# Will this change to a Trainium2 kernel pass its check?

The kernel runs 3 model parts in a row (wan, longf, mobilellm) on the 8 cores of one Trainium2 chip. It is written with Tile and Bass and kept as a source tree under src/, which a build step joins into one file. The check builds it, runs it in the instruction-level simulator with the race detector on, and compares the outputs with a reference. The source before the change passes.

## The change

~~~diff
--- a/src/wan/ffn.py
+++ b/src/wan/ffn.py
@@ -8,11 +8,9 @@
 from src.wan.config import D, EPS, FF_OWN, KT, T, UP_TILES
 from src.wan.mod import mod
 ACC, UP = (0, 1, 2, 3, 4, 5, 6, 7), (4, 5, 6, 7, 0, 1, 2)
-def norm(ctx, t, xb):
+def norm(ctx, xb, cen):
     nc, a = ctx.nc, ctx.arena
     mean, rstd, sq = (a.next(n) for n in ("mean", "rstd", "sq2"))
-    h = a["h2T"]
-    cen = h[:, t]
     ps = ctx.banks.take((3,), (128, 128), F32)
     column_sums(ctx, ps[:], [xb[:, k, :] for k in range(KT)])
     yield
@@ -33,8 +31,8 @@
         for k in range(4 * c, 4 * c + 4):
             nc.vector.tensor_scalar(cen[:, k, :], cen[:, k, :], a["mod_plus"][:, 1, k:k + 1], mod(ctx, 3, k), op0=ALU.mult, op1=ALU.add)
         yield
-def up(ctx, t):
-    nc, vec, hid, h = ctx.nc, ctx.vecs["wan"], ctx.arena["hid"], ctx.arena["h2T"]
+def up(ctx, t, h):
+    nc, vec, hid = ctx.nc, ctx.vecs["wan"], ctx.arena["hid"]
     for c in range(6):
         n, units = min(384, FF_OWN - 384 * c), []
         w = ctx.stream.get(f"w_up.{c}", shape=(12, n))
@@ -42,7 +40,7 @@
             at, size, bank = 128 * (m % 3), min(128, FF_OWN - 128 * m), ctx.banks.take(UP, (128, 128), F32)
             keep = lambda m=m, size=size, bank=bank: nc.scalar.activation(
                 hid[:size, m, 128 * t:128 * t + 128], bank[:size], ACT.Gelu_apprx_tanh, bias=vec.col("b_up", m)[:size])
-            units.append((bank, bank[:size], [(w[:, k, at:at + size], h[:, t, k, :]) for k in range(KT)], keep))
+            units.append((bank, bank[:size], [(w[:, k, at:at + size], h[:, k, :]) for k in range(KT)], keep))
         ctx.tables.use(GELU)
         filled_and_kept(ctx, "up", units, dict(pe=[ctx.stream.slots[f"w_up.{c}"], h], act=[vec.cols]), [hid])
         yield
--- a/src/wan/layer.py
+++ b/src/wan/layer.py
@@ -107,14 +107,15 @@
     mix2, xb2 = [a.next("mixT") for _ in range(2)], [a.next("x2") for _ in range(2)]
     seek = [cross.attend(ctx, t, cq[t], stat[t], stat_in[t], rc[t], mix2[t]) for t in range(2)]
     out2 = [reduce.attention_out(ctx, t, "w_co", mix2[t], xb2[t], "in_co", res=xb[t], bias_row=2) for t in range(2)]
-    norm = [ffn.norm(ctx, t, xb2[t]) for t in range(2)]
+    h2 = [a.next("h2T") for _ in range(2)]
+    norm = [ffn.norm(ctx, xb2[t], h2[t]) for t in range(2)]
     play((query[0], 1), (out[1], 1), (query[0], 2), (out[1], 1), (query[0], 1), (out[1], 1), (seek[0], 1), (out[1], 1), (seek[0], 3),
          (out[1], 1), (seek[0], 1), (out[1], 1), (seek[0], 1), (out[1], 1), (query[1], 1), (seek[0], 1), (query[1], 2), (seek[0], None),
          (out2[0], 1), (query[1], 1), (out2[0], 1), (query[1], 1), (out2[0], 1), (seek[1], 1), (out2[0], 1),
          (seek[1], 3), (out2[0], 1), (seek[1], 1), (out2[0], 1), (seek[1], 1), (out2[0], 1), (norm[0], 1), (seek[1], 1), (norm[0], 1),
          (seek[1], None), (out2[1], 1), (norm[0], 2), (out2[1], 1), (norm[0], 1), (out2[1], 1), (norm[0], 1), (out2[1], 1),
          (norm[0], 1))
-    up = [ffn.up(ctx, t) for t in range(2)]
+    up = [ffn.up(ctx, t, h2[t]) for t in range(2)]
     play((up[0], 1), (out2[1], 2), (up[0], 1), (out2[1], 1), (norm[1], 1), (up[0], 1), (norm[1], 2), (ffn.halve(ctx, 0, xb2[0]), None),
          (up[0], 1), (norm[1], 2), (up[0], 1), (norm[1], None), (up[0], None), (ffn.halve(ctx, 1, xb2[1]), None), (prepare, 1),
          (up[1], 1), (prepare, 1), (up[1], 1), (prepare, None), (up[1], None))
--- a/src/wan/plan.py
+++ b/src/wan/plan.py
@@ -49,7 +49,7 @@
         Buf("rc", (128, 1), F32, s, "w_down", copies=2),
         Buf("mean", (128, 128), F32, "w_ln2", "w_up", copies=2), Buf("rstd", (128, 128), F32, "w_ln2", "w_up", copies=2),
         Buf("sq2", (128, KT, 128), BF16, "w_ln2", "w_up"),
-        Buf("h2T", (128, 2, KT, 128), BF16, "w_ln2", "w_up"),
+        Buf("h2T", (128, KT, 128), BF16, "w_ln2", "w_up", copies=2),
         Buf("hid", (128, UP_TILES, T), BF16, "w_up", "w_down"),
         Buf("x3T", (128, KT, T), BF16, "w_down", "l_qkv"), Buf("x3b", (128, 8, 6, 32), BF16, "w_down", "l_att"),
         Buf("y_rows", (128, 2, 1536), BF16, "w_out", "m_out"),
~~~

## Review

The change splits h2T from one tile with a t dimension into two copies, allocated by a.next in layer.py before the play that runs norm. This search asks where the h2T name, the arena class, the method next and the keyword copies occur in src/.

~~~text
$ grep -rnE 'h2T|copies|class Arena|def next|arena\b.*=' src
src/main.py:10:    with tc.tile_pool(name="arena", bufs=1) as sbuf, tc.tile_pool(name="banks", bufs=1, space=bass.MemoryType.PSUM) as psum:
src/wan/plan.py:16:        Buf("mod_own", (128, 6), F32, s, "w_att", copies=2), Buf("mod_rows", (6, 128), F32, s, "w_att", copies=2),
src/wan/plan.py:17:        Buf("mods_rows", (48, 128), F32, s, "w_att", copies=2), Buf("mods", (128, 72), F32, s, "w_down"),
src/wan/plan.py:25:        Buf("x0h", (128, KT, 128), BF16, s, "w_cross", copies=2), Buf("x2h", (128, 2, KT, 128), BF16, "w_up", "l_in"),
src/wan/plan.py:29:        Buf("xg", (128, 2, T), BF16, "w_kv", "w_q", copies=3), Buf("sq", (128, 6, T), BF16, "w_kv", "w_q"),
src/wan/plan.py:30:        Buf("t1", (128, 2, T), F32, "w_kv", "w_q", copies=2), Buf("t3", (128, 2, T), F32, "w_kv", "w_kv", copies=3),
src/wan/plan.py:32:        Buf("rk", (128, T), F32, "w_kv", "w_att", copies=2),
src/wan/plan.py:35:        Buf("k_own", (128, 6, T), BF16, "w_kv", "w_att"), Buf("k_in", (128, 6, T), BF16, s, "w_att", copies=3),
src/wan/plan.py:36:        Buf("v_own", (128, 2, 768), BF16, "w_kv", "w_att"), Buf("v_in", (128, 2, 768), BF16, s, "w_att", copies=3),
src/wan/plan.py:38:        Buf("p", (128, 1024), BF16, "w_att", "w_ln2", copies=3),
src/wan/plan.py:39:        Buf("pT", (128, 8, 128), BF16, "w_att", "w_ln2", copies=2),
src/wan/plan.py:40:        Buf("st", (128, 8), F32, s, "w_down", copies=6),
src/wan/plan.py:41:        Buf("mixT", (128, 6, 128), BF16, "w_att", "w_up", copies=2),
src/wan/plan.py:42:        Buf("x1", (128, KT, 128), BF16, "w_att", "w_ln2", copies=2), Buf("x2", (128, KT, 128), BF16, "w_cross", "w_up", copies=2),
src/wan/plan.py:43:        Buf("part", (128, 4, 128), BF16, "w_att", "l_qkv", copies=6),
src/wan/plan.py:44:        Buf("in_o", (128, 4, 128), BF16, "w_q", "w_cross", copies=6),
src/wan/plan.py:45:        Buf("in_co", (128, 4, 128), BF16, "w_att", "w_up", copies=6),
src/wan/plan.py:46:        Buf("in_down", (128, 4, 128), BF16, "w_ln2", "l_qkv", copies=6),
src/wan/plan.py:47:        Buf("cqT", (128, 6, 128), BF16, "w_att", "w_ln2", copies=2), Buf("csq", (128, 6, 128), BF16, "w_att", "w_cross", copies=1),
src/wan/plan.py:48:        Buf("cstat", (128, 1), F32, s, "w_down", copies=2), Buf("cstat_in", (128, 1), F32, s, "w_down", copies=2),
src/wan/plan.py:49:        Buf("rc", (128, 1), F32, s, "w_down", copies=2),
src/wan/plan.py:50:        Buf("mean", (128, 128), F32, "w_ln2", "w_up", copies=2), Buf("rstd", (128, 128), F32, "w_ln2", "w_up", copies=2),
src/wan/plan.py:52:        Buf("h2T", (128, 2, KT, 128), BF16, "w_ln2", "w_up"),
src/wan/ffn.py:14:    h = a["h2T"]
src/wan/ffn.py:37:    nc, vec, hid, h = ctx.nc, ctx.vecs["wan"], ctx.arena["hid"], ctx.arena["h2T"]
src/mobilellm/plan.py:18:        Buf("m_kv", (128, KV_WIDTH), BF16, "w_up", "m_att"), Buf("m_kv_in", (128, KV_WIDTH), BF16, start, "m_att", copies=3),
src/mobilellm/plan.py:19:        Buf("m_p", (128, KEYS), BF16, "m_att", "m_att", copies=3), Buf("m_pT", (128, 4, 3, T), BF16, "m_att", "m_att", copies=2),
src/mobilellm/plan.py:20:        Buf("m_st", (128, 4), F32, start, "m_out", copies=6),
src/mobilellm/plan.py:22:        Buf("m_part", (128, 1, 384), BF16, "m_o", "m_down", copies=3),
src/mobilellm/plan.py:23:        Buf("m_in_o", (128, 1, 384), BF16, "l_down", "m_o", copies=3), Buf("m_in_d", (128, 1, 384), BF16, "m_o", "m_down", copies=3),
src/mobilellm/plan.py:26:        Buf("m_gate", (128, 4, T), BF16, "m_ff", "m_ff", copies=2), Buf("m_hid", (128, FF_TILES, T), BF16, "m_ff", "m_down"),
src/mobilellm/plan.py:27:        Buf("m_y", (128, D), BF16, "m_down", "m_out"), Buf("m_hold", (128, 4, 384), BF16, "m_qkv", "m_out", copies=3),
src/schedule.py:26:    arena = Arena(sbuf, [*ring_bufs(stages, "w_cross"), *consts.bufs(stages), *wan_plan.bufs(), *longf_plan.bufs(stages[0]), *mobilellm_plan.bufs(stages[0])], stages)
src/common/arena.py:12:    copies: int = 1
src/common/arena.py:21:        return self.slot_bytes * self.copies
src/common/arena.py:48:class Arena:
src/common/arena.py:57:    def next(self, name):
src/common/arena.py:60:        off = self.offsets[name] + b.slot_bytes * (turn % b.copies)
src/common/stream.py:6:    return [Buf("ring", (128, SLOT), BF16, stages[0], stages[-1], copies=SLOTS), Buf("ring_more", (128, SLOT), BF16, more_from, stages[-1], copies=MORE)]
src/common/stream.py:17:        self.tc, self.arena, self.loads = tc, arena, list(loads)
(51 lines in all)
~~~

The grep showed h2T only in plan.py line 52 and ffn.py lines 14 and 37, and Arena at arena.py line 48 with next at line 57. This read asks how the arena places buffers, what next and the index operator return, and how a tile's lifetime is guarded.

~~~text
$ cat -n src/common/arena.py | sed -n '1,80p'
1	from dataclasses import dataclass
2	from concourse import bass, mybir
3	BANK = 2048
4	LIMIT = 212_800
5	@dataclass(frozen=True)
6	class Buf:
7	    name: str
8	    shape: tuple
9	    dtype: object
10	    first: str
11	    last: str
12	    copies: int = 1
13	    @property
14	    def slot_bytes(self):
15	        n = 1
16	        for d in self.shape[1:]:
17	            n *= d
18	        return -(-n * mybir.dt.size(self.dtype) // 32) * 32
19	    @property
20	    def bytes(self):
21	        return self.slot_bytes * self.copies
22	def place(bufs, stages):
23	    at = {s: i for i, s in enumerate(stages)}
24	    span = {b.name: (at[b.first], at[b.last]) for b in bufs}
25	    long = lambda b: 1 + span[b.name][1] - span[b.name][0]
26	    for key in (lambda b: -b.bytes * long(b), lambda b: -b.bytes * long(b) ** 2, lambda b: -b.bytes * long(b) ** 0.5,
27	                lambda b: (-long(b), -b.bytes), lambda b: -b.bytes, lambda b: (span[b.name][0], -b.bytes)):
28	        placed, lost = _lowest(sorted(bufs, key=key), span)
29	        if not lost:
30	            return placed
31	    raise AssertionError(f"SBUF plan: no room for {lost}")
32	def _lowest(bufs, span):
33	    placed = {}
34	    for b in bufs:
35	        lo, hi = span[b.name]
36	        assert lo <= hi, b.name
37	        taken = sorted((placed[o.name], placed[o.name] + o.bytes) for o in bufs
38	                       if o.name in placed and span[o.name][0] <= hi and lo <= span[o.name][1])
39	        off = 0
40	        for a, z in taken:
41	            if off + b.bytes <= a:
42	                break
43	            off = max(off, z)
44	        if off + b.bytes > LIMIT:
45	            return placed, b.name
46	        placed[b.name] = off
47	    return placed, None
48	class Arena:
49	    def __init__(self, pool, bufs, stages):
50	        self.pool, self.bufs = pool, {b.name: b for b in bufs}
51	        assert len(self.bufs) == len(bufs), "two buffers of one name"
52	        self.offsets, self.made, self.turn = place(bufs, stages), {}, {}
53	    def __getitem__(self, name):
54	        if name not in self.made:
55	            self.made[name] = self.next(name)
56	        return self.made[name]
57	    def next(self, name):
58	        b = self.bufs[name]
59	        turn = self.turn[name] = self.turn.get(name, -1) + 1
60	        off = self.offsets[name] + b.slot_bytes * (turn % b.copies)
61	        return self.pool.tile(list(b.shape), b.dtype, name=f"{name}_{turn}", offset=off)
62	class Banks:
63	    def __init__(self, pool):
64	        self.pool, self.turn, self.count = pool, {}, 0
65	    def take(self, ring, shape, dtype):
66	        turn = self.turn[ring] = self.turn.get(ring, -1) + 1
67	        self.count += 1
68	        bank = ring[turn % len(ring)]
69	        return self.pool.tile(list(shape), dtype, name=f"ps{self.count}", offset=bank * BANK)
~~~

This read, made beside the arena read, asks which instructions norm, up and halve issue in ffn.py, in which order, and which tiles each one names as needing a wait.

~~~text
$ cat -n src/wan/ffn.py | sed -n '1,80p'
1	from src.common.matmul import accumulate
2	from src.common.pipeline import filled_and_kept
3	from src.common.norms import column_sums, rsqrt
4	from src.common.residual import share_and_add
5	from src.common.tables import GELU
6	from src.common.types import ACT, ALU, F32
7	from src.common.vectors import wide
8	from src.wan.config import D, EPS, FF_OWN, KT, T, UP_TILES
9	from src.wan.mod import mod
10	ACC, UP = (0, 1, 2, 3, 4, 5, 6, 7), (4, 5, 6, 7, 0, 1, 2)
11	def norm(ctx, t, xb):
12	    nc, a = ctx.nc, ctx.arena
13	    mean, rstd, sq = (a.next(n) for n in ("mean", "rstd", "sq2"))
14	    h = a["h2T"]
15	    cen = h[:, t]
16	    ps = ctx.banks.take((3,), (128, 128), F32)
17	    column_sums(ctx, ps[:], [xb[:, k, :] for k in range(KT)])
18	    yield
19	    nc.scalar.mul(mean[:], ps[:], 1.0 / D)
20	    for c in range(3):
21	        rows = slice(4 * c, 4 * c + 4)
22	        nc.vector.tensor_sub(cen[:, rows, :], xb[:, rows, :], mean[:].unsqueeze(1).broadcast_to([128, 4, 128]))
23	        nc.scalar.activation(sq[:, rows, :], cen[:, rows, :], ACT.Square)
24	    yield
25	    ps = ctx.banks.take((3,), (128, 128), F32)
26	    column_sums(ctx, ps[:], [sq[:, k, :] for k in range(KT)])
27	    yield
28	    rsqrt(ctx, rstd[:], ps[:], D, EPS)
29	    yield
30	    for c in range(3):
31	        rows = slice(4 * c, 4 * c + 4)
32	        nc.vector.tensor_mul(cen[:, rows, :], cen[:, rows, :], rstd[:].unsqueeze(1).broadcast_to([128, 4, 128]))
33	        for k in range(4 * c, 4 * c + 4):
34	            nc.vector.tensor_scalar(cen[:, k, :], cen[:, k, :], a["mod_plus"][:, 1, k:k + 1], mod(ctx, 3, k), op0=ALU.mult, op1=ALU.add)
35	        yield
36	def up(ctx, t):
37	    nc, vec, hid, h = ctx.nc, ctx.vecs["wan"], ctx.arena["hid"], ctx.arena["h2T"]
38	    for c in range(6):
39	        n, units = min(384, FF_OWN - 384 * c), []
40	        w = ctx.stream.get(f"w_up.{c}", shape=(12, n))
41	        for m in range(3 * c, 3 * c + 3):
42	            at, size, bank = 128 * (m % 3), min(128, FF_OWN - 128 * m), ctx.banks.take(UP, (128, 128), F32)
43	            keep = lambda m=m, size=size, bank=bank: nc.scalar.activation(
44	                hid[:size, m, 128 * t:128 * t + 128], bank[:size], ACT.Gelu_apprx_tanh, bias=vec.col("b_up", m)[:size])
45	            units.append((bank, bank[:size], [(w[:, k, at:at + size], h[:, t, k, :]) for k in range(KT)], keep))
46	        ctx.tables.use(GELU)
47	        filled_and_kept(ctx, "up", units, dict(pe=[ctx.stream.slots[f"w_up.{c}"], h], act=[vec.cols]), [hid])
48	        yield
49	def halve(ctx, t, xb):
50	    ctx.nc.scalar.mul(ctx.arena["x2h"][:, t], xb[:], 0.5)
51	    yield
52	def down(ctx, half_done):
53	    nc, a, hid, out, bias = ctx.nc, ctx.arena, ctx.arena["hid"], ctx.arena["x3T"], ctx.arena["mod_bias"]
54	    def product(c):
55	        slot = f"w_down.{c}"
56	        w, last = ctx.stream.get(slot, shape=(17, 256)), ctx.stream.get(slot, 17 * 256, 64, (256,))
57	        ps = ctx.banks.take(ACC, (128, 2, T), F32)
58	        for j in range(2):
59	            at = 128 * j
60	            accumulate(nc, ps[:, j, :], [(w[:, k, at:at + 128], hid[:, k, :]) for k in range(UP_TILES - 1)]
61	                       + [(last[:, at:at + 128], hid[0:64, UP_TILES - 1, :])])
62	        return ps
63	    def finish(c, part, ps):
64	        for j in range(2):
65	            m = 2 * c + j
66	            nc.scalar.activation(_pair(part)[:, j, :], ps[:, j, :], ACT.Identity, bias=bias[:, 1, m:m + 1], scale=mod(ctx, 5, m))
67	        halves = _pair(part).rearrange("p m (h t) -> p h m t", h=2)
68	        nc.vector.tensor_add(halves, halves, a["x2h"][:, :, 2 * c:2 * c + 2, :])
69	    def add(c, part, got):
70	        nc.vector.tensor_add(out[:, 2 * c:2 * c + 2, :], _pair(part), _pair(got))
71	        if c < 3:
72	            nc.vector.tensor_copy(a["x3b"][:, :, 2 * c:2 * c + 2, :], out[:, 2 * c:2 * c + 2, :].rearrange("p m (b t) -> p b m t", t=32))
73	        if c == 2:
74	            half_done()
75	    yield from share_and_add(ctx, "w_down", "part", "in_down", 6, product, finish, add, lag=1)
76	def _pair(part):
77	    return part[:].rearrange("p a b -> p (a b)").rearrange("p (m t) -> p m t", m=2)
~~~

This read, made beside the arena read, asks in what order layer.py plays the generators around the new a.next calls, and which tiles are taken before them.

~~~text
$ cat -n src/wan/layer.py | sed -n '66,145p'
66	    yield from proj.heads(ctx, "w_q", lambda k: a["hT"][:, :, k, :], lambda i: vec.col("g_qn", i), lambda i: a["bg"][:, i:i + 1],
67	                          lambda i: vec.col("b_q", i), sq, done)
68	    ctx.q_sums = proj.row_sums(ctx, TURN, "q", sq, a["qstat"], a["qstat_in"], [slice(0, 128), slice(128, 256)])
69	    ctx.arrivals = [*ctx.net.forward(ctx.k_sent), *ctx.net.forward(ctx.v_sent)]
70	    yield
71	def source_positions(ctx):
72	    yield from start.memory(ctx)
73	    yield from source.project(ctx)
74	    ctx.source_sent = source.send(ctx)
75	def before_out(ctx):
76	    yield from mod.land(ctx, 24, ctx.nc.tensor)
77	    mod.biases(ctx)
78	    yield
79	    yield from source.finish(ctx, ctx.source_sent)
80	    ctx.net.retire(ctx.nc.vector, "source")
81	    yield
82	def run(ctx, clear_first, fetch_more, prepare, half_done):
83	    a, net, nc = ctx.arena, ctx.net, ctx.nc
84	    ctx.k_in, ctx.v_in, ctx.sums = [a.next("k_in") for _ in range(3)], [a.next("v_in") for _ in range(3)], {}
85	    res = begin(ctx, clear_first, fetch_more)
86	    k, v, small = keys(ctx), values(ctx), after_keys(ctx, res)
87	    play((k, 1), (small, 1), (k, HEADS + 1), (small, 1), (v, 2), (k, None), (v, None), (small, 1), (queries(ctx), None), (small, None))
88	    ctx.stream.hold(net, ctx.arrivals[-1])
89	    drain(mod.own_part(ctx, ["w_mod_b.0", "w_mod_b.1"]), source_positions(ctx))
90	    ctx.vecs["wan"].turn(TURN)
91	    proj.query_scale(ctx, "q", ctx.q_sums, a["qstat"], a["qstat_in"], a["rq"])
92	    pieces = before_out(ctx)
93	    for t in ctx.arrivals[:3]:
94	        net.land(t, nc.tensor)
95	    k_tiles = [a["k_own"], *ctx.k_in]
96	    v_rows = [v[:, t, :] for v in (a["v_own"], *ctx.v_in) for t in range(2)]
97	    mix, xb, cq, stat, stat_in, rc = ([a.next(n) for _ in range(2)] for n in ("mixT", "x1", "cqT", "cstat", "cstat_in", "rc"))
98	    look = attention.attend(ctx, k_tiles, v_rows, mix)
99	    out = [reduce.attention_out(ctx, t, "w_o", mix[t], xb[t], "in_o", half_res=res[t], scale=2, bias_row=0) for t in range(2)]
100	    query = [cross.queries(ctx, t, xb[t], cq[t], stat[t], stat_in[t]) for t in range(2)]
101	    play((look, 3))
102	    for t in ctx.arrivals[3:]:
103	        net.land(t, nc.tensor)
104	    play((look, 1), (pieces, 1), (look, 1), (pieces, 1), (look, 1), (pieces, 1), (look, 3), (pieces, 1), (look, 1), (pieces, None), (out[0], 1), (look, 1), (out[0], 1), (look, 1), (out[0], 1), (look, 1), (out[0], 1), (look, 1),
105	         (out[0], 1), (look, 1), (out[0], 1), (look, None), (out[0], 1), (query[0], 1))
106	    net.retire(nc.tensor, "k_near", "k_far", "k_hop", "v_near", "v_far", "v_hop")
107	    mix2, xb2 = [a.next("mixT") for _ in range(2)], [a.next("x2") for _ in range(2)]
108	    seek = [cross.attend(ctx, t, cq[t], stat[t], stat_in[t], rc[t], mix2[t]) for t in range(2)]
109	    out2 = [reduce.attention_out(ctx, t, "w_co", mix2[t], xb2[t], "in_co", res=xb[t], bias_row=2) for t in range(2)]
110	    norm = [ffn.norm(ctx, t, xb2[t]) for t in range(2)]
111	    play((query[0], 1), (out[1], 1), (query[0], 2), (out[1], 1), (query[0], 1), (out[1], 1), (seek[0], 1), (out[1], 1), (seek[0], 3),
112	         (out[1], 1), (seek[0], 1), (out[1], 1), (seek[0], 1), (out[1], 1), (query[1], 1), (seek[0], 1), (query[1], 2), (seek[0], None),
113	         (out2[0], 1), (query[1], 1), (out2[0], 1), (query[1], 1), (out2[0], 1), (seek[1], 1), (out2[0], 1),
114	         (seek[1], 3), (out2[0], 1), (seek[1], 1), (out2[0], 1), (seek[1], 1), (out2[0], 1), (norm[0], 1), (seek[1], 1), (norm[0], 1),
115	         (seek[1], None), (out2[1], 1), (norm[0], 2), (out2[1], 1), (norm[0], 1), (out2[1], 1), (norm[0], 1), (out2[1], 1),
116	         (norm[0], 1))
117	    up = [ffn.up(ctx, t) for t in range(2)]
118	    play((up[0], 1), (out2[1], 2), (up[0], 1), (out2[1], 1), (norm[1], 1), (up[0], 1), (norm[1], 2), (ffn.halve(ctx, 0, xb2[0]), None),
119	         (up[0], 1), (norm[1], 2), (up[0], 1), (norm[1], None), (up[0], None), (ffn.halve(ctx, 1, xb2[1]), None), (prepare, 1),
120	         (up[1], 1), (prepare, 1), (up[1], 1), (prepare, None), (up[1], None))
121	    down = ffn.down(ctx, half_done)
122	    play((down, 6))
123	    return down
~~~

This read, made beside the arena read, asks which buffers share stages w_ln2 to w_up with h2T and whether their declared stages decide the placement.

~~~text
$ cat -n src/wan/plan.py | sed -n '1,70p'
1	from concourse import bass
2	from src.common.arena import Buf
3	from src.common.stream import Load, tall
4	from src.common.types import BF16, F32
5	from src.wan.config import FF_OWN, KT, MEM, T, UP_TILES
6	STAGES = ["w_start", "w_mod", "w_kv", "w_q", "w_mem", "w_att", "w_cross", "w_ln2", "w_up", "w_down", "w_out"]
7	def bufs():
8	    s = "w_start"
9	    return [
10	        Buf("cond_rows", (12, 128), BF16, s, s), Buf("condT", (128, 12), BF16, s, "w_att"),
11	        Buf("b_vrows", (72, 128), BF16, s, s), Buf("b_vcols", (128, 72), F32, s, "w_att"),
12	        Buf("e_vrows", (24, 128), BF16, s, "w_mod"), Buf("e_vcols", (128, 24), F32, s, "w_q"),
13	        Buf("w_vrows", (96, 128), BF16, s, "w_mem"), Buf("w_vcols", (128, 96), F32, s, "w_down"),
14	        Buf("s_vrows", (8, 128), BF16, s, "w_mem"), Buf("s_vcols", (128, 8), F32, s, "w_mem"),
15	        Buf("bg", (128, 12), F32, s, "w_q"), Buf("gg", (128, 2), F32, s, "w_mem"), Buf("bg_source", (128, 2), F32, s, "w_mem"),
16	        Buf("mod_own", (128, 6), F32, s, "w_att", copies=2), Buf("mod_rows", (6, 128), F32, s, "w_att", copies=2),
17	        Buf("mods_rows", (48, 128), F32, s, "w_att", copies=2), Buf("mods", (128, 72), F32, s, "w_down"),
18	        Buf("mod_plus", (128, 2, KT), F32, s, "w_up"), Buf("mod_bias", (128, 3, KT), F32, s, "w_down"),
19	        Buf("x_rows", (128, 2, 1536), BF16, s, "w_q"), Buf("n_rows", (128, 2, 1536), BF16, s, "w_mod"),
20	        Buf("bn", (128, 2, 3, 6), F32, s, s), Buf("mv", (128, 2, 2), F32, s, s),
21	        Buf("nT", (128, 2, KT, 128), BF16, s, "w_mod"),
22	        Buf("mem_rows", (128, 2, 1536), BF16, s, "w_mem"), Buf("memT", (128, KT, MEM), BF16, "w_q", "w_mem"),
23	        Buf("ck_part", (128, 2, MEM), BF16, "w_mem", "w_att"), Buf("cv_part", (128, 2, 192), BF16, "w_mem", "w_att"),
24	        Buf("ck_sq", (128, 2, MEM), BF16, "w_mem", "w_mem"), Buf("ck_sum", (1, MEM), F32, "w_mem", "w_att"), Buf("ck_sums", (8, MEM), F32, s, "w_att"),
25	        Buf("x0h", (128, KT, 128), BF16, s, "w_cross", copies=2), Buf("x2h", (128, 2, KT, 128), BF16, "w_up", "l_in"),
26	        Buf("hT", (128, 2, KT, 128), BF16, "w_mod", "w_q"),
27	        Buf("cs_rows", (128, 2, 2, 64), BF16, s, "w_kv"), Buf("cs_twice", (128, 2, 2, 128), BF16, s, "w_kv"),
28	        Buf("cosT", (128, T), F32, s, "w_q"), Buf("sinT", (128, T), F32, s, "w_q"),
29	        Buf("xg", (128, 2, T), BF16, "w_kv", "w_q", copies=3), Buf("sq", (128, 6, T), BF16, "w_kv", "w_q"),
30	        Buf("t1", (128, 2, T), F32, "w_kv", "w_q", copies=2), Buf("t3", (128, 2, T), F32, "w_kv", "w_kv", copies=3),
31	        Buf("kstat", (128, T), F32, "w_kv", "w_q"), Buf("kstat_in", (128, T), F32, s, "w_kv"),
32	        Buf("rk", (128, T), F32, "w_kv", "w_att", copies=2),
33	        Buf("qstat", (128, 2), F32, s, "w_down"), Buf("qstat_in", (128, 2), F32, s, "w_down"), Buf("rq", (128, 2), F32, s, "w_down"),
34	        Buf("ck", (128, 6, MEM), BF16, s, "w_ln2"), Buf("cv", (128, 2, 768), BF16, s, "w_ln2"),
35	        Buf("k_own", (128, 6, T), BF16, "w_kv", "w_att"), Buf("k_in", (128, 6, T), BF16, s, "w_att", copies=3),
36	        Buf("v_own", (128, 2, 768), BF16, "w_kv", "w_att"), Buf("v_in", (128, 2, 768), BF16, s, "w_att", copies=3),
37	        Buf("qT", (128, 6, T), BF16, "w_q", "w_att"),
38	        Buf("p", (128, 1024), BF16, "w_att", "w_ln2", copies=3),
39	        Buf("pT", (128, 8, 128), BF16, "w_att", "w_ln2", copies=2),
40	        Buf("st", (128, 8), F32, s, "w_down", copies=6),
41	        Buf("mixT", (128, 6, 128), BF16, "w_att", "w_up", copies=2),
42	        Buf("x1", (128, KT, 128), BF16, "w_att", "w_ln2", copies=2), Buf("x2", (128, KT, 128), BF16, "w_cross", "w_up", copies=2),
43	        Buf("part", (128, 4, 128), BF16, "w_att", "l_qkv", copies=6),
44	        Buf("in_o", (128, 4, 128), BF16, "w_q", "w_cross", copies=6),
45	        Buf("in_co", (128, 4, 128), BF16, "w_att", "w_up", copies=6),
46	        Buf("in_down", (128, 4, 128), BF16, "w_ln2", "l_qkv", copies=6),
47	        Buf("cqT", (128, 6, 128), BF16, "w_att", "w_ln2", copies=2), Buf("csq", (128, 6, 128), BF16, "w_att", "w_cross", copies=1),
48	        Buf("cstat", (128, 1), F32, s, "w_down", copies=2), Buf("cstat_in", (128, 1), F32, s, "w_down", copies=2),
49	        Buf("rc", (128, 1), F32, s, "w_down", copies=2),
50	        Buf("mean", (128, 128), F32, "w_ln2", "w_up", copies=2), Buf("rstd", (128, 128), F32, "w_ln2", "w_up", copies=2),
51	        Buf("sq2", (128, KT, 128), BF16, "w_ln2", "w_up"),
52	        Buf("h2T", (128, 2, KT, 128), BF16, "w_ln2", "w_up"),
53	        Buf("hid", (128, UP_TILES, T), BF16, "w_up", "w_down"),
54	        Buf("x3T", (128, KT, T), BF16, "w_down", "l_qkv"), Buf("x3b", (128, 8, 6, 32), BF16, "w_down", "l_att"),
55	        Buf("y_rows", (128, 2, 1536), BF16, "w_out", "m_out"),
56	    ]
57	def loads(ins, rank):
58	    out = [Load("w_mod_a", ((0, 128, (12, 384)), None, tall(ins["wan_w_mod"], bass.ds(rank * 384, 384))))]
59	    def tall12(w, c, n=384):
60	        out.append(Load(f"{w}.{c}", ((0, 128, (12, n)), None, tall(ins["wan_" + w], slice(384 * c, 384 * c + n)))))
61	    for w in ("w_k", "w_v", "w_q"):
62	        for c in range(2):
63	            tall12(w, c)
64	    for c in range(2):
65	        at = bass.ds(rank * 768 + 3072 + 384 * c, 384)
66	        out.append(Load(f"w_mod_b.{c}", ((0, 128, (12, 384)), None, tall(ins["wan_w_mod"], at))))
67	    out.append(Load("w_ckv", ((0, 128, (12, 192)), None, tall(ins["wan_w_ck"], slice(0, 192))),
68	                    ((12 * 192, 128, (12, 192)), None, tall(ins["wan_w_cv"], slice(0, 192)))))
69	    for w in ("w_o", "w_cq", "w_co"):
70	        for c in range(2):
~~~

The reads gave: place sorts by bytes and stages; h2T keeps stages w_ln2 to w_up and 2*12*128*2 = 6144 bytes per partition; the tile now exists before line 111's play, while in_o, x0h and csq end at w_cross. Hazards: shared bytes with tiles still used in that play, lost wait on the whole tile in up, changed order of waits. This search in docs asks how Tile treats a tile placed over older tiles in manual schedule, when those older tiles are used after the newer tile has been made.

~~~text
$ grep -rnE 'offset=|overlapping tile|same bytes|released|stale|earlier tile' docs
(library or docs, not printed)
~~~

Beside the docs search, the cross module holds query and seek, two of the generators that the play at line 111 runs after the new allocation; this read asks for the names query and seek use.

~~~text
$ cat -n src/wan/cross.py | sed -n '1,80p'
1	from src.common.matmul import accumulate
2	from src.common.order import pipeline
3	from src.common.softmax import flip
4	from src.common.tables import LN_EXP
5	from src.common.types import ACT, ALU, AXIS, F32
6	from src.common.vectors import wide
7	from src.wan.config import HEADS, KT
8	from src.wan.proj import query_scale
9	S, TR, AV, ACC = (4, 5, 6, 7), (3,), (2,), (0, 1)
10	def queries(ctx, t, xb, cq, stat, stat_in):
11	    nc, a, vec = ctx.nc, ctx.arena, ctx.vecs["wan"]
12	    sq, ps = a.next("csq"), {}
13	    def products(g, n):
14	        ps[g] = ctx.banks.take(ACC, (128, n, 128), F32)
15	        for j in range(n):
16	            i = 4 * g + j
17	            w = ctx.stream.get(f"w_cq.{i // 3}", shape=(12, 384))
18	            at = 128 * (i % 3)
19	            accumulate(nc, ps[g][:, j, :], [(w[:, k, at:at + 128], xb[:, k, :]) for k in range(KT)])
20	    def keep(g, n):
21	        rows = slice(4 * g, 4 * g + n)
22	        nc.vector.tensor_add(cq[:, rows, :], ps[g][:], wide(vec.col("b_cq", 4 * g, n), 128))
23	        nc.scalar.activation(sq[:, rows, :], cq[:, rows, :], ACT.Square)
24	    products(0, 4)
25	    yield
26	    products(1, 2)
27	    keep(0, 4)
28	    yield
29	    keep(1, 2)
30	    yield
31	    ps = ctx.banks.take(ACC, (128, 1), F32)
32	    accumulate(nc, ps[:], [(sq[:, i, :], ctx.consts.ones[:, 0:1]) for i in range(HEADS)])
33	    yield
34	    nc.vector.tensor_copy(stat[:], ps[:])
35	    ctx.sums[t] = ctx.net.swap(f"cq{t}", stat_in, stat)
36	    yield
37	def attend(ctx, t, cq, stat, stat_in, rc, mix):
38	    nc, a, vec = ctx.nc, ctx.arena, ctx.vecs["wan"]
39	    ck, cv, ps, p, pT, st, out = a["ck"], a["cv"], {}, {}, {}, {}, {}
40	    for u in range(3):
41	        ps[u], st[u] = ctx.banks.take(S, (128, 2, 256), F32), a.next("st")
42	        for j in range(2):
43	            nc.tensor.matmul(ps[u][:, j, :], cq[:, 2 * u + j, :], ck[:, 2 * u + j, :], start=True, stop=True)
44	    yield
45	    for u in range(3):
46	        nc.vector.tensor_reduce(st[u][:, 0:2], ps[u][:], axis=AXIS.X, op=ALU.max, negate=True)
47	    yield
48	    query_scale(ctx, f"cq{t}", ctx.sums[t], stat, stat_in, rc)
49	    yield
50	    def weights(u):
51	        p[u] = a.next("p")
52	        nc.vector.tensor_scalar(st[u][:, 2:4], st[u][:, 0:2], rc[:], None, op0=ALU.mult)
53	        ctx.tables.use(LN_EXP)
54	        for j in range(2):
55	            nc.scalar.activation(p[u][:, 256 * j:256 * j + 256], ps[u][:, j, :], ACT.Exp, bias=st[u][:, 2 + j:3 + j], scale=rc[:], accum_out=st[u][:, 4 + j:5 + j])
56	    def turn(u):
57	        nc.vector.reciprocal(st[u][:, 6:8], st[u][:, 4:6])
58	        for j in range(2):
59	            part = p[u][:, 256 * j:256 * j + 256]
60	            nc.vector.tensor_scalar(part, part, st[u][:, 6 + j:7 + j], None, op0=ALU.mult)
61	        pT[u] = a.next("pT")
62	        flip(ctx, TR, p[u][:, 0:512], [(128 * b, 128) for b in range(4)], pT[u][:, 0:4, :], nc.vector.tensor_copy)
63	    def sums(u):
64	        g = u // 2
65	        if u != 1:
66	            out[g] = ctx.banks.take(AV, (128, 4, 128), F32)
67	        for j in range(2):
68	            i = 2 * u + j
69	            accumulate(nc, out[g][:, i - 4 * g, :], [(cv[:, b, 128 * i:128 * i + 128], pT[u][:, 2 * j + b, :]) for b in range(2)])
70	    def keep(u):
71	        if u:
72	            g, n = u // 2, 4 if u == 1 else 2
73	            nc.vector.tensor_add(mix[:, 4 * g:4 * g + n, :], out[g][:, 0:n, :], wide(vec.col("b_cv", 4 * g, n), 128))
74	    yield from pipeline(3, (0, weights), (1, turn), (3, keep), (2, sums))
~~~

Beside the docs search, filled_and_kept takes the pe list in which up names h; this read asks what it does with that list.

~~~text
$ cat -n src/common/pipeline.py | sed -n '1,60p'
1	def filled_and_kept(ctx, name, units, reads, writes):
2	    nc, n = ctx.nc, len(units)
3	    filled, kept = ctx.net.local(name + "_filled"), ctx.net.local(name + "_kept")
4	    banks = [bank for bank, _, _, _ in units]
5	    with ctx.tc.tile_critical(done={(filled, n): reads["pe"], (kept, n): [*banks, *reads["act"], *writes]}):
6	        for u, (_, out, pairs, keep) in enumerate(units):
7	            for i, (lhsT, rhs) in enumerate(pairs):
8	                last = nc.tensor.matmul(out, lhsT, rhs, start=i == 0, stop=i == len(pairs) - 1)
9	            last.then_inc(filled, 1)
10	            nc.scalar.wait_ge(filled, u + 1)
11	            keep().then_inc(kept, 1)
~~~

The docs search pointed to 02-tile.md lines 48 to 65 for offsets. cross.py line 12 takes csq in queries, pipeline.py line 5 names h in done for filled. What does Tile do when tiles share bytes and the older one is used later?

~~~text
$ cat -n docs/trainium-docs/programming-models/02-tile.md | sed -n '44,68p'
(library or docs, not printed)
~~~

Beside the offset rules, this search in the docs asks how tile_critical and its done argument order reads of a tile such as h.

~~~text
$ grep -rnE 'done=|manual_schedule|tile_critical\(' docs/trainium-docs/programming-models/02-tile.md
(library or docs, not printed)
~~~

For a tile placed with offset=, 02-tile.md line 48 holds its first write back until previously written tiles there are no longer used. The second search pointed to further lines on done=; this read asks how listed tiles are ordered.

~~~text
$ cat -n docs/trainium-docs/programming-models/02-tile.md | sed -n '116,180p'
(library or docs, not printed)
~~~

pipeline.py line 5 lists tiles per value. Hazard left: unwritten h2 at up, or the wrong count of norm steps. How does play count steps?

~~~text
$ cat -n src/common/order.py | sed -n '1,40p'
1	def drain(*stages):
2	    for s in stages:
3	        for _ in s:
4	            pass
5	def chain(*stages):
6	    for s in stages:
7	        yield from s
8	def play(*steps):
9	    for stage, n in steps:
10	        if n is None:
11	            drain(stage)
12	        for _ in range(n or 0):
13	            next(stage, None)
14	def along(main, *lanes):
15	    owed = [0.0] * len(lanes)
16	    for step, _ in enumerate(main):
17	        for n, (stage, first, rate) in enumerate(lanes):
18	            if step >= first:
19	                owed[n] += rate
20	            while owed[n] >= 1.0:
21	                owed[n] -= 1.0
22	                next(stage, None)
23	        yield
24	    for stage, _, _ in lanes:
25	        yield from stage
26	def pipeline(n, *steps):
27	    for i in range(n + max(skew for skew, _ in steps)):
28	        for skew, work in steps:
29	            if 0 <= i - skew < n:
30	                work(i - skew)
31	        yield
~~~

order.py lines 8 to 13 count steps: norm[0] gets seven, its full yields, before up starts; norm[1] drains before up[1]. Does the changed kernel pass the check?

## Verdict

1. The change splits h2T into two tiles of 3072 bytes per partition, made before line 111's play; up[t] reads and lists its own tile.
2. Placement: arena.py lines 14 to 47 use total bytes and stages. 2*12*128*2 = 6144 equals 2*(12*128*2), and the list order is kept, so offsets stay. Turns 0 and 1 give different slots.
3. Early creation: tiles of stage w_cross, such as csq and in_o, remain in use. For tiles placed with offset=, 02-tile.md line 48 puts the wait for the last use of previous tiles on those bytes at the first write. layer.py line 107 already makes a mixT tile over mix before out[1] has read it.
4. Unwritten reads: norm[0] receives 1+1+2+1+1+1 = 7 steps, its 4+3 yields, before up[0]. norm[1] drains before up[1].
5. Lost wait: one tile formerly joined up[0] and norm[1]. They touch different halves, now different tiles. pipeline.py line 5 lists the right tile at filled, and under done= Tile makes body instructions wait for earlier writes of what they access (02-tile.md line 153).
6. Counts: filled rises on tensor matmuls, kept on scalar activations; neither value changes, and values count from entry.
7. Likely outcome: passes.

Forecast: passes.

## The check

~~~text
tile_stack_wan_longf_mobilellm.py: 49 modules, 1930 lines
Relative error of output 0 in the simulator: 4.532e-03
Relative error of output 1 in the simulator: 7.582e-03
Relative error of output 2 in the simulator: 7.756e-03
1 passed
~~~

## What the pass rests on

The changed kernel passed, with errors of 4.532e-03, 7.582e-03 and 7.756e-03. The choice that weighs most is the second slot of h2T, which lets norm[1] write while up[0] still reads. Does the kernel stop without it, and does the message name the h2T tiles and tell the build from the run?

The two slots of h2T keep norm[1]'s writes off the bytes that up[0] reads. With one slot, arena.py line 60 puts both tiles at one offset, so tensor_sub in ffn.py line 20, first writing h2[1], must wait for up[0]'s last matmuls. layer.py issues norm[1]'s second column_sums on the tensor engine before up[0]'s fourth chunk; it needs Square of h2[1]. With manual order the waits likely form a cycle, which Tile's scheduler should find as a deadlock at the build.

~~~diff
--- a/src/wan/plan.py
+++ b/src/wan/plan.py
@@ -49,7 +49,7 @@
         Buf("rc", (128, 1), F32, s, "w_down", copies=2),
         Buf("mean", (128, 128), F32, "w_ln2", "w_up", copies=2), Buf("rstd", (128, 128), F32, "w_ln2", "w_up", copies=2),
         Buf("sq2", (128, KT, 128), BF16, "w_ln2", "w_up"),
-        Buf("h2T", (128, KT, 128), BF16, "w_ln2", "w_up", copies=2),
+        Buf("h2T", (128, KT, 128), BF16, "w_ln2", "w_up", copies=1),
         Buf("hid", (128, UP_TILES, T), BF16, "w_up", "w_down"),
         Buf("x3T", (128, KT, T), BF16, "w_down", "l_qkv"), Buf("x3b", (128, 8, 6, 32), BF16, "w_down", "l_att"),
         Buf("y_rows", (128, 2, 1536), BF16, "w_out", "m_out"),
~~~

Deadlock at the build: Tile's scheduler reports that the tile h2T_1 waits for the release of h2T_0, while up[0]'s remaining matmuls stand behind norm[1]'s column_sums on the tensor engine; the simulator likely does not start.

~~~text
tile_stack_wan_longf_mobilellm.py: 49 modules, 1930 lines
E   concourse.bass_interp.DeadlockException: Deadlock detected!
E   Tile h2T_1_10648 (needed by I-14468, InstTensorTensor from src/wan/ffn.py:20) is waiting for a slot of tag 'offset=122880 bytes=3072 bufs=1 align_bytes=32' of pool 'arena' (bufs=1); all of that tag's slots are held by h2T_0_10647.
E   If the tiles on a line above must be live at the same time, raise bufs= for their tag or give some of them another tag.
E   If tiles on the same bytes must be live at the same time, give one of them other bytes, for example with offset= or a larger ring window.
Core 0 deadlocked waiting for tile slot h2T_1_10648 (space=SB, bytes=393216, tag=Some("offset=122880 bytes=3072 bufs=1 align_bytes=32_arena_95")) in I-14468
(cores stuck: [0]; every core's waits and its program are in check.log)
1 failed
~~~

## Why

The changed kernel passes with h2T split in two: src/wan/plan.py gives it copies=2, so src/common/arena.py puts h2T_0 and h2T_1 in different slots, and norm[t] and up[t] in src/wan/ffn.py receive the same h2[t]. src/wan/layer.py plays norm[1]'s subtraction and second column_sums before up[0]'s fourth chunk, which still reads h2[0]. The run with copies=1 bears this out: Tile's scheduler stopped the build because h2T_1, needed at ffn.py line 20, waited for the slot held by h2T_0. The message prints that wait; the rest of the cycle is read from layer.py and ffn.py. No run isolates the early creation of the tiles or the list in filled_and_kept. With norm[1] played between up[0]'s steps, separate bytes for the two halves held, in one tile or two, while one shared slot deadlocked.

Read before the verdict: src/common/arena.py:1-80, src/wan/ffn.py:1-80, src/wan/layer.py:66-145, src/wan/plan.py:1-70, src/wan/cross.py:1-80, src/common/pipeline.py:1-60, docs/trainium-docs/programming-models/02-tile.md:44-68, docs/trainium-docs/programming-models/02-tile.md:116-180, src/common/order.py:1-40.
